# Will this change to a Trainium2 kernel pass its check?

The kernel runs 3 model parts in a row (pythia, gemma, granited) on the 8 cores of one Trainium2 chip. It is written with Tile and Bass and kept as a source tree under src/, which a build step joins into one file. The check builds it, runs it in the instruction-level simulator with the race detector on, and compares the outputs with a reference. The source before the change passes.

## The change

~~~diff
--- a/src/common/stream.py
+++ b/src/common/stream.py
@@ -17,20 +17,20 @@
         self.ring.rotate(-n)
         return lanes
     @contextmanager
-    def section(self, name, before_dma=lambda: None):
+    def section(self, name):
         done = {}
         with self.tc.tile_critical(name=name, done=done) as section:
-            yield Section(self, done, section, before_dma)
+            yield Section(self, done, section)
         self.seen.append(section)
-    def follow(self, owner, loads, holds=None):
-        return LoadList(self, owner, loads, holds)
+    def follow(self, owner, loads):
+        return LoadList(self, owner, loads)
     def load(self, queue, out, in_):
         self.seen.append(queue.dma_start(out=out, in_=in_).ins)
     def hold_section(self, section, inst, why):
         behind(self.tc, section, inst.ins, why)
 class Section:
-    def __init__(self, stream, done, critical, before_dma):
-        self.stream, self.done, self.critical, self.before_dma = stream, done, critical, before_dma
+    def __init__(self, stream, done, critical):
+        self.stream, self.done, self.critical = stream, done, critical
         self.count, self.paced, self.turn = {}, None, 0
     def issue(self, load):
         sp, last = self.stream.nc.sync, {}
@@ -44,7 +44,6 @@
             if load.pace:
                 lane = self.paced[self.turn % load.pace]
                 self.turn += 1
-            self.before_dma()
             if load.pace and lane in self.count:
                 sp.wait_ge(lane, self.count[lane])
             sp.dma_start(out=out, in_=in_).then_inc(lane, 16)
@@ -53,35 +52,30 @@
             self.done.setdefault((lane, count), []).extend(load.tiles)
         return last
 class LoadList:
-    def __init__(self, stream, owner, loads, holds):
-        self.stream, self.owner, self.loads, self.holds = stream, owner, iter(loads), holds or {}
-        self.signals = stream.tc.alloc_semaphore(f"{owner}_signals") if holds else None
-        self.tiles, self.last_dma = {}, {}
-        self.queued = self.issued = self.given = self.newest_used = 0
+    def __init__(self, stream, owner, loads):
+        self.stream, self.owner, self.loads = stream, owner, iter(loads)
+        self.tiles, self.bursts = {}, 0
+        self.signals, self.given = None, 0
+    def issue(self, name, loads, signals=0):
+        with self.stream.section(f"{self.owner}_{name}") as section:
+            if signals:
+                self.stream.nc.sync.wait_ge(self.signals, signals)
+            for load in loads:
+                section.issue(load)
+        self.tiles.update((load.key, load.tiles[0]) for load in loads)
+        return section.critical
     def until(self, key):
         loads = []
         while not loads or loads[-1].key != key:
-            load = next(self.loads)
-            loads.append(load)
-            self.queued += len(load.moves)
-            self.tiles[load.key], self.last_dma[load.key] = load.tiles[0], self.queued - 1
-        name = key if isinstance(key, str) else "_".join(map(str, key))
-        with self.stream.section(f"{self.owner}_{name}", self.hold_next) as section:
-            for load in loads:
-                section.issue(load)
-        return section.critical
-    def __getitem__(self, key):
-        self.newest_used = max(self.newest_used, self.last_dma[key])
-        return self.tiles[key]
-    def hold_next(self):
-        if self.issued in self.holds:
-            self.stream.nc.sync.wait_ge(self.signals, self.holds[self.issued])
-        self.issued += 1
+            loads.append(next(self.loads))
+        return self.issue(key if isinstance(key, str) else "_".join(map(str, key)), loads)
+    def burst(self, n):
+        self.bursts += 1
+        self.issue(f"burst{self.bursts}", [next(self.loads) for _ in range(n)], self.given)
     def signal(self, engine):
-        if not self.holds:
-            return
+        self.signals = self.signals or self.stream.tc.alloc_semaphore(f"{self.owner}_signals")
         engine.nop().then_inc(self.signals, 1)
         self.given += 1
-        for dma, signals in self.holds.items():
-            assert signals != self.given or dma > self.newest_used, (dma, signals)
+    def __getitem__(self, key):
+        return self.tiles[key]
 
--- a/src/gemma/plan.py
+++ b/src/gemma/plan.py
@@ -13,7 +13,7 @@
     "kv_all": area(161.5, 4, "p_out", "g_mid"),
     "x_rows": area(165.5, 2.25, "p_out", "g_mid"),
     "tables": area(167.75, 4, "p_out", "g_mid"),
-    "sums": area(171.75, 2.75, "p_out", "r0d"),
+    "sums": area(171.75, 2.75, "p_out", "r2b"),
     "w_gu0": area(0, 27, "g_attn", "g_mid"),
     "recv_o": area(27, 18, "g_attn", "g_mid"),
     "part_o": area(45, 9, "g_attn", "g_mid"),
@@ -25,24 +25,24 @@
     "act": area(145.5, 2, "g_attn", "g_up"),
     "a_work": area(174.5, 14, "g_attn", "g_mid"),
     "q_work": area(188.5, 8.5, "g_attn", "g_mid"),
-    "small": area(198.5, 8.25, "g_attn", "r0d"),
-    "hid0": area(152.5, 4.5, "g_mid", "r0a"),
-    "hid1": area(157, 4.5, "g_mid", "r0c"),
+    "small": area(198.5, 8.25, "g_attn", "r2b"),
+    "hid0": area(152.5, 4.5, "g_mid", "r0b"),
+    "hid1": area(157, 4.5, "g_mid", "r1d"),
     "w_gu1": area(77.5, 27, "g_up"),
     "w_gu2": area(27, 27, "g_up"),
-    "w_down0": area(0, 13.5, "g_up", "r0c"),
-    "w_down1": area(13.5, 13.5, "g_up", "r0c"),
-    "w_down2": area(104.5, 13.5, "g_up", "r0c"),
-    "recv": area(54, 18, "g_down", "r0d"),
-    "part": area(27, 9, "g_down", "r0d"),
-    "o_mine": area(169.5, 2.25, "g_down", "r0d"),
-    "work": area(144.5, 3, "g_down", "r0d"),
+    "w_down0": area(0, 13.5, "g_up", "r1d"),
+    "w_down1": area(13.5, 13.5, "g_up", "r1d"),
+    "w_down2": area(104.5, 13.5, "g_up", "r1d"),
+    "recv": area(54, 18, "g_down", "r2b"),
+    "part": area(27, 9, "g_down", "r2b"),
+    "o_mine": area(169.5, 2.25, "g_down", "r2b"),
+    "work": area(144.5, 3, "g_down", "r2b"),
     "acc": banks(0, 4, "p_out", "g_down"),
     "turned": banks(4, 2, "p_out", "g_down"),
     "short": banks(6, 2, "p_out", "g_down"),
-    "acc_beside": banks(0, 2, "r0a", "r0d"),
-    "turned_beside": banks(2, 1, "r0a", "r0d"),
-    "short_beside": banks(3, 1, "r0a", "r0d"),
+    "acc_beside": banks(0, 2, "r0a", "r2b"),
+    "turned_beside": banks(2, 1, "r0a", "r2b"),
+    "short_beside": banks(3, 1, "r0a", "r2b"),
 }
 SCRATCH = {
     "q_work": {"junk": 1, "by_cos": 1, "by_sin": 1, "rotated": 4},
--- a/src/gemma/stage_down.py
+++ b/src/gemma/stage_down.py
@@ -50,7 +50,7 @@
     L.exchange.settle()
     L.open_window("end", first.tile)
     L.y = [first] + [Output(L, L.t[f"recv{c}"]) for c in range(NCH - 1)]
-SCRIPT = "D00 D01 D02 X00 D03 D04 D05 X01 D06 D07 X02 D10 D11 D12 X10 D13 S0 D14 N0 F0"
+SCRIPT = "D00 D01 D02 X00 D03 D04 D05 X01 D06 D07 X02 D10 D11 D12 X10 S0 D13 N0 F0"
 def table(L):
     step = lambda do: lambda *numbers: do(L, *numbers)
     return {
--- a/src/granited/layer.py
+++ b/src/granited/layer.py
@@ -2,18 +2,17 @@
 from src.common.names import ALU, F32, P
 from src.common.program import Layer
 from src.granited.config import B
-from src.granited.loads import HOLDS, LAST_OF, all_loads
+from src.granited.loads import all_loads
 from src.granited.plan import WINDOWS
 from src.granited.tables import Tables
 class Granited(Layer):
     def __init__(self, program):
         super().__init__(program, "granited", WINDOWS)
-        self.beside = "_beside"
     def psum(self):
-        return self.ring("products" + self.beside, [P, 512], F32)
+        return self.ring("products", [P, 512], F32)
     def gather(self, name, src, key=None, pattern=GATHER):
-        window = self.first if name in WINDOWS["first"].buffers else self.rest
-        window.gather(self.t[name][:], src, pattern, key)
+        window = next(w for w, spec in WINDOWS.items() if name in spec.buffers)
+        getattr(self, window).gather(self.t[name][:], src, pattern, key)
         return self.t[name]
     def source(self, tag, shape, dtype, align=32):
         self.exchange.settle_key(tag)
@@ -21,14 +20,11 @@
     def weight(self, l, tag, slot):
         n = {"q": 4, "v": 8, "o": 8, "d": 2}[tag]
         return self.w[l, f"{tag}{slot // n}"][:, slot % n]
-    def load(self, stage):
-        self.w.until(LAST_OF[stage])
     def load_early(self):
-        self.w = self.stream.follow("granited", all_loads(self), HOLDS)
-        self.load("g_up")
+        self.w = self.stream.follow("granited", all_loads(self))
+        self.w.until((0, "gu2"))
     def build_early(self):
-        self.load("g_down")
-        self.open_window("first")
+        self.open_window("gathers0")
         self.tables = Tables(self)
 def x_tile(xa, j):
     return xa[:, j // 2, B * (j % 2) : B * (j % 2) + B]
--- a/src/granited/loads.py
+++ b/src/granited/loads.py
@@ -3,9 +3,7 @@
 from src.common.weights import stacked
 from src.granited.config import LAYERS
 from src.granited.plan import PAGES, pages
-PACE = {(0, "k0"): 8, (0, "o0"): 7, (2, "kv"): 6}
-HOLDS = {}
-LAST_OF = {stage: [(l, key) for l, key, _ in pages(stage)][-1] for stage in PAGES}
+PACE = {(0, "k0"): 8, (0, "gu3"): 3}
 def layer_loads(ins, l):
     rows = {
         n: ins[n][l].rearrange("(r q t) n -> q r (t n)", r=8, t=4 if n == "w_down" else 2)
@@ -17,19 +15,20 @@
     k = ins["k_past"][l].rearrange("(i b) o (h s) e -> (b h) i (o s e)", i=2, h=8)
     v = ins["v_past"][l].rearrange("(w c) o (h s) e -> (c h) w (o s e)", c=2, h=64)
     o = stacked(ins["w_o"][l])
-    loads = {"kv": ((2, 8, 128), [(0, rows["w_k"]), (1, rows["w_v"])])}
+    loads = {"kv": ((2, 8, 128), [((0,), rows["w_k"]), ((1,), rows["w_v"])])}
     def cut(name, src, tiles, n, m, width):
         for i in range(tiles):
             part = src[:, n * i : n * (i + 1)]
             slices = [slice(a, a + m) for a in range(0, n, m)]
-            loads[f"{name}{i}"] = (n, width), [(s, part[:, s]) for s in slices]
-    cut("k", k, 2, 1, 1, 2048)
+            loads[f"{name}{i}"] = (n, width), [((s,), part[:, s]) for s in slices]
+    for n in range(2):
+        loads[f"k{n}"] = (1, 2048), [((slice(0, 1), c), k[:, n : n + 1, c]) for c in (slice(0, 1024), slice(1024, 2048))]
     cut("q", rows["w_q"], 2, 4, 2 if l else 4, 512)
     cut("v", v, 2, 8, 4 if l else 8, 256)
     cut("o", o, 2, 8, 4 if l else 8, 256)
     cut("d", rows["w_down"], 4, 2, 1, 1024)
     for n in range(8):
-        loads[f"gu{n}"] = (2, 1, 1024), [(m, rows[w][:, n : n + 1]) for m, w in ((0, "w_gate"), (1, "w_up"))]
+        loads[f"gu{n}"] = (2, 1, 1024), [((m,), rows[w][:, n : n + 1]) for m, w in ((0, "w_gate"), (1, "w_up"))]
     return loads
 def all_loads(L):
     pace, loads = None, [layer_loads(L.ins, l) for l in range(LAYERS)]
@@ -38,5 +37,5 @@
             pace = PACE.get((l, key)) or pace
             shape, moves = loads[l][key]
             t = L.place(f"{key}_{l}", [P, *shape], BF16)
-            yield Load((l, key), t, [(t[:, where], src) for where, src in moves], pace)
+            yield Load((l, key), t, [(t[(slice(None), *where)], src) for where, src in moves], pace)
 
--- a/src/granited/plan.py
+++ b/src/granited/plan.py
@@ -5,31 +5,28 @@
 AREAS = {
     "gathered0": area(76, 5, "g_down", "r1a"),
     "squares0": area(101.75, 0.5, "g_down", "r1a"),
-    "gathered1": area(54, 13, "r1a", "r2d"),
-    "squares1": area(67, 0.75, "r1a", "r2d"),
+    "gathered1": area(147.5, 5, "r1a", "r2a"),
+    "squares1": area(152.5, 0.5, "r1a", "r2a"),
+    "gathered2": area(0, 8, "r2a", "r2d"),
+    "squares2": area(8, 0.25, "r2a", "r2d"),
     "table32": area(103, 0.75, "g_down", "r2d"),
     "consts": area(138, 6.5, "g_down", "r2d"),
-    "kt0": area(85.5, 8.25, "r0a", "r2b"),
-    "kt1": area(147.5, 8.25, "r0c", "r1b"),
+    "kt": area(85.5, 8.25, "r0a", "r2b"),
     "small": area(36, 9, "r0a", "r2d"),
-    "products_beside": banks(4, 4, "r0a", "r0d"),
-    "keys_beside": banks(4, 4, "r0a", "r0d"),
-    "products": banks(0, 4, "r1a", "r2d"),
-    "keys": banks(4, 4, "r1a", "r2d"),
+    "products": banks(4, 4, "r0a", "r2d"),
+    "keys": banks(4, 4, "r0a", "r2d"),
 }
 PAGES = {
     "g_up": {0: "k0 147.5 k1 72 kv 118 q0 122 q1 161.5 v0 165.5 v1 174.5 o0 178.5 o1 182.5 gu0 186.5 gu1 190.5 gu2 194.5"},
     "g_down": {0: "gu3 45 gu4 49 gu5 93.75 gu6 97.75 gu7 126 d0 130 d1 134"},
-    "r0b": {0: "d2 72 d3 118", 1: "k0 122 k1 161.5 kv 81"},
-    "r0c": {1: "q0 165.5 q1 174.5 v0 178.5 v1 182.5"},
-    "r0d": {1: "o0 186.5 o1 190.5 gu0 194.5 gu1 45 gu2 49 gu3 93.75 gu4 97.75 gu5 126"},
-    "r1a": {
-        1: "gu6 130 gu7 134 d0 72 d1 118 d2 0 d3 4",
-        2: "k0 8 k1 12 kv 16 q0 20 q1 104.5 v0 108.5 v1 112.5 o0 27 o1 31 gu0 68 gu1 198.5 gu2 202.5 gu3 157 gu4 122 "
-           "gu5 161.5 gu6 169.5",
-    },
-    "r1b": {2: "gu7 81 d0 165.5 d1 174.5"},
-    "r1c": {2: "d2 178.5 d3 182.5"},
+    "r0b": {0: "d2 147.5 d3 72", 1: "k0 118 k1 122 kv 161.5 q0 81"},
+    "r0c": {1: "q1 165.5 v0 174.5 v1 178.5 o0 182.5"},
+    "r0d": {1: "o1 186.5 gu0 190.5 gu1 194.5 gu2 45 gu3 49 gu4 93.75 gu5 97.75 gu6 126"},
+    "r1a": {1: "gu7 130 d0 134 d1 72 d2 118 d3 122", 2: "k0 153"},
+    "r1b": {2: "k1 161.5 kv 81 q0 165.5"},
+    "r1c": {2: "q1 174.5 v0 178.5 v1 182.5 o0 186.5"},
+    "r1d": {2: "o1 190.5 gu0 194.5 gu1 45 gu2 49 gu3 93.75 gu4 97.75 gu5 126 gu6 130"},
+    "r2a": {2: "gu7 12 d0 16 d1 20 d2 104.5 d3 108.5"},
 }
 LAST_USE = {"k": "a", "kv": "a", "q": "a", "v": "b", "o": "b", "gu": "c", "d": "d"}
 def pages(stage):
@@ -45,10 +42,10 @@
         yield name, (gathered, [P, CORES, 4 * B if name.startswith("hid") else 2 * B])
         if name.startswith("x"):
             yield f"{name}_ss", (squares, [CORES, 2 * B])
-FIRST = dict(buffers("mix0 xm0 hid0 xa1", "gathered0", "squares0"))
-REST = {
-    **dict(buffers("mix1 xm1 hid1 xa2 mix2 xm2 hid2", "gathered1", "squares1")),
-    "last": ("gathered1", [B, CORES, 256]),
-}
-WINDOWS = {"first": Spec(FIRST, len(FIRST), counted=True), "rest": Spec(REST, len(REST))}
+WINDOWS = {}
+for n, names in enumerate(("mix0 xm0 hid0 xa1", "mix1 xm1 hid1 xa2", "mix2 xm2 hid2")):
+    found = dict(buffers(names, f"gathered{n}", f"squares{n}"))
+    if n == 2:
+        found["last"] = ("gathered2", [B, CORES, 256])
+    WINDOWS[f"gathers{n}"] = Spec(found, len(found), counted=True)
 
--- a/src/granited/project.py
+++ b/src/granited/project.py
@@ -3,13 +3,13 @@
 from src.common.pe import accumulate, copy_halves, grouped, product, transposes
 from src.granited.config import B, D, E, EPS, KTW, KV
 from src.granited.layer import pick_rows, x_tile
-def alloc_keys(L, l):
-    L.kt = L.place(f"kt{l % 2}", [128, 16, KTW], BF16)
+def alloc_keys(L):
+    L.kt = L.place("kt", [128, 16, KTW], BF16)
 def prep_keys(L, l, group):
     nc = L.nc
     dst = L.kt[:, :, 0:KV].rearrange("p b (h s) -> p b h s", s=32)
     for half, copy in ((0, nc.scalar.copy), (1, nc.vector.tensor_copy)):
-        ps = L.ring("keys" + L.beside, [128, 4, 16, 8], BF16)
+        ps = L.ring("keys", [128, 4, 16, 8], BF16)
         first = 8 * group + 4 * half
         transposes(nc, [
             (
--- a/src/granited/stage_decoder.py
+++ b/src/granited/stage_decoder.py
@@ -9,18 +9,17 @@
 from src.granited.residual import Residual, first_x, sum_squares
 LN_EXP, TANH = "natural_log_exp_and_others", "exp_and_others"
 ORDERS = (
-    "keys0 keys1 keys2 keys3 rope first kv q score Y0 r0b load soft D15 X11 turn mix tanh D16 D17 X12 D20 input "
-    "D21 out D22 D23 S1 N1 F1 X20 r0c load D24 gate_up D25 D26 ahead D27 X21 D30 D31 next0 D32 D33 X30 S2 N2 F2 "
-    "D34 D35 D36 D37 X31 r0d load Y1 down send next1 next2 next3 S3 N3 F3",
-    "r1a E Y2 Y3 rest load kv q r1b load score soft turn mix tanh out r1c load gate_up ahead next0 r1d down send "
-    "next1 next2 next3",
-    "r2a kv q r2b score soft turn mix tanh out r2c gate_up r2d down",
+    "signal L7 keys0 keys1 keys2 keys3 rope D14 first kv q score Y0 r0b soft D15 X11 turn mix L3 tanh D16 D17 X12 input "
+    "out L3 r0c D20 D21 S1 N1 F1 gate_up L4 r0d D22 D23 X20 D24 down ahead send L8 D25 next0 next1 next2 next3",
+    "r1a open1 kv q score r1b soft D26 turn mix L3 tanh D27 X21 D30 Y1 out L3 r1c D31 D32 gate_up L4 r1d D33 X30 D34 "
+    "S2 N2 F2 down ahead send L8 D35 D36 next0 next1 next2 next3 D37 X31 Y2",
+    "r2a open2 kv q score r2b soft turn mix L5 tanh S3 N3 F3 E out L3 r2c gate_up r2d down Y3",
 )
 def begin(L, y):
     L.arena.enter("r0a")
     L.tables.take_selections()
     L.nc.scalar.preload_act_table_set(LN_EXP)
-    alloc_keys(L, 0)
+    alloc_keys(L)
     L.tables.take_x(y)
     L.residual = Residual(L)
 def load_input(L):
@@ -32,25 +31,22 @@
 def send(L, l):
     L.xa, rows = L.residual.send(f"xa{l + 1}", L.y)
     L.sum_squares = lambda: sum_squares(L, rows)
-def ahead(L, l):
-    alloc_keys(L, l + 1)
+def ahead(L):
+    alloc_keys(L)
     L.nc.scalar.preload_act_table_set(LN_EXP)
-def enter(L, stage):
-    L.arena.enter(stage)
-    if stage == "r1a":
-        L.beside = ""
 def run(L, beside):
     for l in range(LAYERS):
+        stages = {f"r{l}{part}": (lambda stage: lambda: L.arena.enter(stage))(f"r{l}{part}") for part in "abcd"}
         run_script(ORDERS[l], {
-            **{f"r{l}{part}": (lambda stage: lambda: enter(L, stage))(f"r{l}{part}") for part in "abcd"},
-            "load": lambda: L.load(L.arena.stage),
+            **stages, **beside, "L": lambda n: L.w.burst(n), "signal": lambda: L.w.signal(L.nc.vector),
+            "open": lambda n: L.open_window(f"gathers{n}"),
             "keys": lambda n: prep_keys(L, l, n), "next": lambda n: prep_keys(L, l + 1, n),
-            "rope": lambda: L.tables.rope(L.psum()), "first": lambda: first_x(L), "rest": lambda: L.open_window("rest"),
+            "rope": lambda: L.tables.rope(L.psum()), "first": lambda: first_x(L),
             "kv": lambda: project_kv(L, l), "q": lambda: project_q(L, l), "score": lambda: scores(L, l),
             "soft": lambda: softmax(L, l), "turn": lambda: turn(L, l), "mix": lambda: mix(L, l),
             "tanh": lambda: L.nc.scalar.preload_act_table_set(TANH), "input": lambda: load_input(L),
-            "out": lambda: out(L, l), "gate_up": lambda: gate_up(L, l), "ahead": lambda: ahead(L, l),
-            "down": lambda: down(L, l), "send": lambda: send(L, l), **(beside if l < 2 else {}),
+            "out": lambda: out(L, l), "gate_up": lambda: gate_up(L, l), "ahead": lambda: ahead(L),
+            "down": lambda: down(L, l), "send": lambda: send(L, l),
         }, nc=L.nc)
     see_all(L.tc, L.nc.sync, [*L.stream.seen, *L.exchange.seen])
     finish(L, L.residual.last(L.y))
~~~

## Review

The diff rewrites LoadList in src/common/stream.py: burst waits on self.signals for the count given so far, and section loses before_dma. How does Section.issue pick its lanes and make the queue wait, and what does the critical section record as done?

~~~text
$ cat -n src/common/stream.py | sed -n '1,80p'
1	from collections import deque
2	from contextlib import contextmanager
3	from src.common.order import behind
4	LANES = 16
5	PACED = 8
6	class Load:
7	    def __init__(self, key, tiles, moves, pace=0):
8	        self.key, self.moves, self.pace = key, moves, pace
9	        self.tiles = tiles if isinstance(tiles, list) else [tiles]
10	class Stream:
11	    def __init__(self, tc):
12	        self.tc, self.nc = tc, tc.nc
13	        self.ring = deque(tc.alloc_semaphore(f"lane{n}") for n in range(LANES))
14	        self.seen = []
15	    def take(self, n):
16	        lanes = [self.ring[i] for i in range(n)]
17	        self.ring.rotate(-n)
18	        return lanes
19	    @contextmanager
20	    def section(self, name, before_dma=lambda: None):
21	        done = {}
22	        with self.tc.tile_critical(name=name, done=done) as section:
23	            yield Section(self, done, section, before_dma)
24	        self.seen.append(section)
25	    def follow(self, owner, loads, holds=None):
26	        return LoadList(self, owner, loads, holds)
27	    def load(self, queue, out, in_):
28	        self.seen.append(queue.dma_start(out=out, in_=in_).ins)
29	    def hold_section(self, section, inst, why):
30	        behind(self.tc, section, inst.ins, why)
31	class Section:
32	    def __init__(self, stream, done, critical, before_dma):
33	        self.stream, self.done, self.critical, self.before_dma = stream, done, critical, before_dma
34	        self.count, self.paced, self.turn = {}, None, 0
35	    def issue(self, load):
36	        sp, last = self.stream.nc.sync, {}
37	        if load.pace:
38	            self.paced = self.paced or self.stream.take(PACED)
39	        else:
40	            (lane,) = self.stream.take(1)
41	            if lane in self.count:
42	                sp.wait_ge(lane, self.count[lane])
43	        for out, in_ in load.moves:
44	            if load.pace:
45	                lane = self.paced[self.turn % load.pace]
46	                self.turn += 1
47	            self.before_dma()
48	            if load.pace and lane in self.count:
49	                sp.wait_ge(lane, self.count[lane])
50	            sp.dma_start(out=out, in_=in_).then_inc(lane, 16)
51	            self.count[lane] = last[lane] = self.count.get(lane, 0) + 16
52	        for lane, count in last.items():
53	            self.done.setdefault((lane, count), []).extend(load.tiles)
54	        return last
55	class LoadList:
56	    def __init__(self, stream, owner, loads, holds):
57	        self.stream, self.owner, self.loads, self.holds = stream, owner, iter(loads), holds or {}
58	        self.signals = stream.tc.alloc_semaphore(f"{owner}_signals") if holds else None
59	        self.tiles, self.last_dma = {}, {}
60	        self.queued = self.issued = self.given = self.newest_used = 0
61	    def until(self, key):
62	        loads = []
63	        while not loads or loads[-1].key != key:
64	            load = next(self.loads)
65	            loads.append(load)
66	            self.queued += len(load.moves)
67	            self.tiles[load.key], self.last_dma[load.key] = load.tiles[0], self.queued - 1
68	        name = key if isinstance(key, str) else "_".join(map(str, key))
69	        with self.stream.section(f"{self.owner}_{name}", self.hold_next) as section:
70	            for load in loads:
71	                section.issue(load)
72	        return section.critical
73	    def __getitem__(self, key):
74	        self.newest_used = max(self.newest_used, self.last_dma[key])
75	        return self.tiles[key]
76	    def hold_next(self):
77	        if self.issued in self.holds:
78	            self.stream.nc.sync.wait_ge(self.signals, self.holds[self.issued])
79	        self.issued += 1
80	    def signal(self, engine):
~~~

Lines 34 to 54 count lanes from zero in every section, and before_dma at line 47 is the hold hook; line 53 ties tiles to a lane and count. From the ORDERS hunk of the diff: which functions run behind the tokens, and what ends the run?

~~~text
$ cat -n src/granited/stage_decoder.py | sed -n '1,75p'
1	from src.common.handover import Output
2	from src.common.names import BF16
3	from src.common.order import run_script, see_all
4	from src.common.pe import copy_in_turn, transposes
5	from src.granited.attend import mix, scores, softmax, turn
6	from src.granited.config import B, LAYERS
7	from src.granited.mlp import down, gate_up, out_proj
8	from src.granited.project import alloc_keys, prep_keys, project_kv, project_q
9	from src.granited.residual import Residual, first_x, sum_squares
10	LN_EXP, TANH = "natural_log_exp_and_others", "exp_and_others"
11	ORDERS = (
12	    "keys0 keys1 keys2 keys3 rope first kv q score Y0 r0b load soft D15 X11 turn mix tanh D16 D17 X12 D20 input "
13	    "D21 out D22 D23 S1 N1 F1 X20 r0c load D24 gate_up D25 D26 ahead D27 X21 D30 D31 next0 D32 D33 X30 S2 N2 F2 "
14	    "D34 D35 D36 D37 X31 r0d load Y1 down send next1 next2 next3 S3 N3 F3",
15	    "r1a E Y2 Y3 rest load kv q r1b load score soft turn mix tanh out r1c load gate_up ahead next0 r1d down send "
16	    "next1 next2 next3",
17	    "r2a kv q r2b score soft turn mix tanh out r2c gate_up r2d down",
18	)
19	def begin(L, y):
20	    L.arena.enter("r0a")
21	    L.tables.take_selections()
22	    L.nc.scalar.preload_act_table_set(LN_EXP)
23	    alloc_keys(L, 0)
24	    L.tables.take_x(y)
25	    L.residual = Residual(L)
26	def load_input(L):
27	    L.tables.halve_gains()
28	    L.residual.load(L.tables.x_own)
29	def out(L, l):
30	    L.xm, rows = L.residual.send(f"xm{l}", out_proj(L, l))
31	    L.sum_squares = lambda: sum_squares(L, rows)
32	def send(L, l):
33	    L.xa, rows = L.residual.send(f"xa{l + 1}", L.y)
34	    L.sum_squares = lambda: sum_squares(L, rows)
35	def ahead(L, l):
36	    alloc_keys(L, l + 1)
37	    L.nc.scalar.preload_act_table_set(LN_EXP)
38	def enter(L, stage):
39	    L.arena.enter(stage)
40	    if stage == "r1a":
41	        L.beside = ""
42	def run(L, beside):
43	    for l in range(LAYERS):
44	        run_script(ORDERS[l], {
45	            **{f"r{l}{part}": (lambda stage: lambda: enter(L, stage))(f"r{l}{part}") for part in "abcd"},
46	            "load": lambda: L.load(L.arena.stage),
47	            "keys": lambda n: prep_keys(L, l, n), "next": lambda n: prep_keys(L, l + 1, n),
48	            "rope": lambda: L.tables.rope(L.psum()), "first": lambda: first_x(L), "rest": lambda: L.open_window("rest"),
49	            "kv": lambda: project_kv(L, l), "q": lambda: project_q(L, l), "score": lambda: scores(L, l),
50	            "soft": lambda: softmax(L, l), "turn": lambda: turn(L, l), "mix": lambda: mix(L, l),
51	            "tanh": lambda: L.nc.scalar.preload_act_table_set(TANH), "input": lambda: load_input(L),
52	            "out": lambda: out(L, l), "gate_up": lambda: gate_up(L, l), "ahead": lambda: ahead(L, l),
53	            "down": lambda: down(L, l), "send": lambda: send(L, l), **(beside if l < 2 else {}),
54	        }, nc=L.nc)
55	    see_all(L.tc, L.nc.sync, [*L.stream.seen, *L.exchange.seen])
56	    finish(L, L.residual.last(L.y))
57	def finish(L, res):
58	    nc = L.nc
59	    o = L.small("osb", [B, 128, 2], BF16)
60	    for t in range(2):
61	        ps = L.ring("products", [B, 128], BF16)
62	        transposes(nc, [(ps[:], res[:, 32 * t : 32 * t + 32])], L.ident[:])
63	        copy_in_turn(nc, t + 1)(o[:, :, t], ps[:])
64	    y = Output(L, L.gather("last", o[:].rearrange("b q t -> b (q t)"), "o"))
65	    y.store(slice(None), y.tile[:].rearrange("b r n -> b (r n)"), by_all=True, queue=nc.scalar)
~~~

The lines of stream.py settle how lanes are counted and nothing about the windows. The diff turns the two windows first and rest into three counted Spec windows and moves the gathers of layers 1 and 2 to other areas; granited/layer.py gathers through them. Where does src/common/exchange.py tell counted windows apart, and who increments and waits on their semaphores?

~~~text
$ cat -n src/common/exchange.py | sed -n '1,80p'
1	from typing import NamedTuple
2	import concourse.bass as bass
3	from concourse.libnrt import PhysicalAddress, get_dma_mask_from_physical, logical_to_physical_core_id
4	from src.common.names import CORES, ENG, GROUP
5	from src.common.order import no_dep
6	GATHER = "R p f -> S p R f"
7	SCATTER = "R p S f -> S p R f"
8	RING = 56
9	IN_FLIGHT = 6
10	DMA_ENGINES = 16
11	class Spec(NamedTuple):
12	    buffers: dict
13	    arrivals: int
14	    counted: bool = False
15	    @property
16	    def slots(self):
17	        return self.arrivals + (IN_FLIGHT if self.counted else 0)
18	class Exchange:
19	    def __init__(self, tc):
20	        self.tc, self.nc = tc, tc.nc
21	        self.sent = []
22	        self.seen = []
23	        self.windows = 0
24	    def open(self, name, buffers, slots, counted=False):
25	        self.windows += 1
26	        return Window(self, name, buffers, slots, counted)
27	    def settle(self, left=0):
28	        while len(self.sent) > left:
29	            self.wait_sent(0)
30	    def settle_key(self, key):
31	        for i in reversed(range(len(self.sent))):
32	            if self.sent[i][4] == key:
33	                self.wait_sent(i)
34	    def wait_sent(self, i):
35	        window, slot, n, source, _ = self.sent.pop(i)
36	        window.cc.wait_inc(slot, n, acquire_for_writing=[source], block_collective=True)
37	        window.free_sent.append(slot)
38	class Window:
39	    def __init__(self, exchange, name, buffers, slots, counted):
40	        self.exchange, self.counted = exchange, counted
41	        every = [b[:] for b in buffers]
42	        sems = RING if exchange.windows == 1 else slots
43	        with exchange.tc.collective(replica_groups=GROUP, sems=sems, shared_outs=every, stream=name) as cc:
44	            cc.wait_entry_barrier(synchronizes=every)
45	        self.cc, self.free, self.free_sent = cc, list(cc.sems)[-slots:], []
46	    def slot(self):
47	        return self.free.pop(0)
48	    def sent_slot(self):
49	        if not self.counted:
50	            return None
51	        self.exchange.settle(IN_FLIGHT - 1)
52	        return self.free_sent.pop() if self.free_sent else self.slot()
53	    def gather(self, out, in_, pattern, key=None, **sizes):
54	        self._broadcast("repeat", out, in_, pattern, key, sizes)
55	    def scatter(self, out, in_, pattern, key=None, **sizes):
56	        self._broadcast("rearrange", out, in_, pattern, key, sizes)
57	    def _broadcast(self, form, out, in_, pattern, key, sizes):
58	        sent, recv = self.sent_slot(), self.slot()
59	        inc = self.cc.remote_dma_broadcast_einops(
60	            out, in_, remote_sem=recv, local_sem=sent, sizes=sizes or None, **{form: pattern}
61	        )
62	        self.exchange.seen.append(self.cc.wait_inc(recv, inc, acquire=[out]).ins)
63	        if self.counted:
64	            n = self.exchange.nc.gpsimd.remote_dma_broadcast_local_sem_inc
65	            self.exchange.sent.append((self, sent, n, in_, key))
66	        else:
67	            self.exchange.seen.append(self.cc.last_trigger.ins)
68	    def send(self, moves_of, engines, out, source, arrivals, key=None):
69	        sent, recv = self.sent_slot(), self.slot()
70	        ends = set()
71	        for arm in self.exchange.tc.SwitchCoreId([ENG.Pool], n=128):
72	            rank = arm.logical % CORES
73	            moves = moves_of(rank)
74	            self.cc.remote_dma_fused(transfers_to(arm, moves, recv.sem, engines), local_sem=sent)
75	            ends.add(len(moves) * engines)
76	            if arrivals(rank):
77	                self.cc.wait_inc(recv, arrivals(rank), acquire=[out])
78	        (end,) = ends
79	        self.exchange.sent.append((self, sent, end, source, key))
80	    def to_pair(self, halves, mine):
~~~

exchange.py lines 62 to 67 show the split: a counted gather is listed in sent, an uncounted one records its trigger in seen. Opened hazards: final sends never awaited at the finish of stage_decoder.py lines 55 to 65, reused sources, window memory, burst signals, lane reuse, and placement. Which lines settle sends, open windows, or wait on them?

~~~text
$ grep -rnE 'settle|open_window|counted|exchange\.(open|seen|sent)|\.source\(|gather\(|signal|hold_section|see_all|beside|EXIT|last_trigger' src
src/pythia/stage_out.py:31:    L.open_window("out_window", L.y.tile)
src/schedule.py:49:    decoder.run(granited, beside=gemma_down.table(gemma))
src/gemma/layer.py:10:        self.rotary, self.beside = [], ""
src/gemma/layer.py:20:        return self.ring("acc" + self.beside, shape, F32)
src/gemma/layer.py:22:        return self.ring("turned" + self.beside, shape, dtype)
src/gemma/layer.py:24:        return self.ring("short" + self.beside, shape, F32)
src/gemma/layer.py:29:        self.open_window("pair")
src/gemma/plan.py:43:    "acc_beside": banks(0, 2, "r0a", "r0d"),
src/gemma/plan.py:44:    "turned_beside": banks(2, 1, "r0a", "r0d"),
src/gemma/plan.py:45:    "short_beside": banks(3, 1, "r0a", "r0d"),
src/gemma/plan.py:59:    }, arrivals=2 * NCH, counted=True),
src/gemma/plan.py:63:    }, arrivals=3 * NCH, counted=True),
src/gemma/plan.py:64:    "end": Spec({f"recv{c}": ("recv", [P, CORES, DS]) for c in range(NCH)}, sum(map(len, PIECES)) + NCH, counted=True),
src/gemma/stage_attention.py:43:    L.open_window("rows")
src/gemma/stage_down.py:12:        L.exchange.settle_key(("part", c - 2))
src/gemma/stage_down.py:50:    L.exchange.settle()
src/gemma/stage_down.py:51:    L.open_window("end", first.tile)
src/gemma/stage_down.py:58:        "F": step(finish), "Y": step(store), "E": L.exchange.settle,
src/gemma/stage_down.py:62:    L.beside = "_beside"
src/gemma/stage_up.py:61:    L.stream.hold_section(section, L.x1t_ready[1], "leave the DMA engines to the exchanges of the first chunks")
src/gemma/oproj.py:14:        L.exchange.settle_key(("part_o", c - 2))
src/gemma/oproj.py:82:    L.exchange.settle_key(("x1t", c - 3))
src/gemma/oproj.py:89:    L.rows.gather(L.h2T[:, c], L.x1t[c][:], GATHER, ("x1t", c))
src/common/stream.py:29:    def hold_section(self, section, inst, why):
src/common/stream.py:58:        self.signals = stream.tc.alloc_semaphore(f"{owner}_signals") if holds else None
src/common/stream.py:78:            self.stream.nc.sync.wait_ge(self.signals, self.holds[self.issued])
src/common/stream.py:80:    def signal(self, engine):
src/common/stream.py:83:        engine.nop().then_inc(self.signals, 1)
src/common/stream.py:85:        for dma, signals in self.holds.items():
src/common/stream.py:86:            assert signals != self.given or dma > self.newest_used, (dma, signals)
src/common/order.py:22:def see_all(tc, engine, done):
src/common/rows.py:32:    def gather(self, window, out, mine):
src/common/rows.py:33:        window.gather(out, mine, "R (b i) f -> S (R i) b f", b=CORES)
src/common/columns.py:30:            "g": lambda k: [chunk.region.gather() for chunk in of(k)],
src/common/columns.py:39:    def gather(self):
src/common/columns.py:41:        columns.window.gather(self.every.rearrange("p (r c) -> p r c", c=c), self.mine[:, 0:c], GATHER)
src/common/exchange.py:14:    counted: bool = False
src/common/exchange.py:17:        return self.arrivals + (IN_FLIGHT if self.counted else 0)
src/common/exchange.py:24:    def open(self, name, buffers, slots, counted=False):
src/common/exchange.py:26:        return Window(self, name, buffers, slots, counted)
(84 lines in all)
~~~

The list was cut before granited, but gemma/stage_down.py line 58 maps E to L.exchange.settle, and the new ORDERS place E once, before the out of layer 2, so no full settle behind the later counted gathers has been seen yet. Which lines of granited gather, take sources or place rings?

~~~text
$ grep -rnE 'L\.gather\(|settle|L\.source\(|def (ring|small|place|open_window|gather|source)|\.small\(|\.ring\(|self\.(gather|source)\(|arena\.enter' src/granited
src/granited/layer.py:13:        return self.ring("products" + self.beside, [P, 512], F32)
src/granited/layer.py:14:    def gather(self, name, src, key=None, pattern=GATHER):
src/granited/layer.py:18:    def source(self, tag, shape, dtype, align=32):
src/granited/layer.py:19:        self.exchange.settle_key(tag)
src/granited/layer.py:20:        return self.small(tag, shape, dtype, align=align)
src/granited/layer.py:36:    junk = L.small("junk", [128, 32], F32)
src/granited/mlp.py:17:    st = L.small("stm", [128, 8], F32)
src/granited/mlp.py:23:    th = L.small("th", [128, 128], F32)
src/granited/mlp.py:25:    ga = L.small("ga", [128, 128], F32)
src/granited/mlp.py:27:    hid = L.small("hid", [128, 128], BF16)
src/granited/mlp.py:29:    ht = L.source("ht", [128, 128], BF16, DMA_ALIGN)
src/granited/mlp.py:32:    L.hid = L.gather(f"hid{l}", ht[:], "ht")
src/granited/project.py:12:        ps = L.ring("keys" + L.beside, [128, 4, 16, 8], BF16)
src/granited/project.py:24:    st = L.small("st", [128, 8], F32)
src/granited/project.py:25:    lr = L.small("lr", [128, 32], F32)
src/granited/project.py:26:    L.r = L.small("r", [128, 32], F32)
src/granited/project.py:27:    L.kvs = L.small("kvs", [128, 128], BF16)
src/granited/project.py:37:    qt = L.small("qt", [128, 64], BF16)
src/granited/attend.py:13:    st = L.small("st2", [128, 8], F32)
src/granited/attend.py:15:    p = L.p = L.small("p", [128, KTW], BF16)
src/granited/attend.py:19:    diag = L.diag = L.small("diag", [128, 128], BF16)
src/granited/attend.py:21:    hotp = L.hotp = L.small("hotp", [128, 32], BF16)
src/granited/attend.py:59:def gather_mix(L, l, mx):
src/granited/attend.py:61:    mt = L.source("mt", [128, 2, B], BF16, DMA_ALIGN)
src/granited/attend.py:62:    part = L.small("part", [64, 128], F32)
src/granited/attend.py:73:    L.mix = L.gather(f"mix{l}", mt[:].rearrange("p t b -> p (t b)"), "mt")
src/granited/stage_decoder.py:20:    L.arena.enter("r0a")
src/granited/stage_decoder.py:39:    L.arena.enter(stage)
src/granited/stage_decoder.py:59:    o = L.small("osb", [B, 128, 2], BF16)
src/granited/stage_decoder.py:61:        ps = L.ring("products", [B, 128], BF16)
src/granited/stage_decoder.py:64:    y = Output(L, L.gather("last", o[:].rearrange("b q t -> b (q t)"), "o"))
src/granited/residual.py:16:        self.gx = L.small("gx", [128, 64], F32, bufs=2)
src/granited/residual.py:28:        self.x = L.small("resid", [128, 64], F32, bufs=2)
src/granited/residual.py:33:        pay = L.source("pay", [128, 64], BF16, DMA_ALIGN)
src/granited/residual.py:41:        got = L.gather(name, pay[:], "pay")
src/granited/residual.py:42:        x = L.small("resid", [128, 64], F32, bufs=2)
src/granited/residual.py:46:        sq = L.small("sq", [128, 64], BF16)
src/granited/residual.py:50:        row = L.source("row", [1, 2 * B], BF16)
src/granited/residual.py:53:        got_ss = L.gather(name + "_ss", row[:], "row", ONE_ROW)
src/granited/residual.py:58:        out = self.L.small("lastx", [128, 64], BF16)
(42 lines in all)
~~~

A counted send that is not awaited may matter at the end or at a reused semaphore. Where does lib/concourse define any check on outstanding collective sends?

~~~text
$ grep -rnE 'acquire_for_writing|block_collective|local_sem|never waited|not waited|outstanding|unwaited|without a wait' lib/concourse
(library or docs, not printed)
~~~

The pattern pointed to lib/concourse/open_sends.py lines 2, 167 and 654 to 656, a build check on sends with a local semaphore. In src/granited, residual.py lines 41 and 53, mlp.py line 32 and stage_decoder.py line 64 gather after the single E. When does that check refuse a kernel: for any open send at the end, or only for some?

~~~text
$ cat -n lib/concourse/open_sends.py | sed -n '610,670p'
(library or docs, not printed)
~~~

The grep of src/granited showed settle_key at layer.py:19 and no other settle, with 40 of its 42 lines printed. Whether the last sends are awaited may depend on the code that runs after decoder.run in src/schedule.py, or on Output.store and the program. Which lines in src settle, wait for sends or close the kernel?

~~~text
$ grep -rnE 'settle|wait_sent|def (open_window|store|finish|small|ring)|exchange\.open|\.seen|critical_wait|decoder\.run|drain|end_kernel|barrier' src
src/pythia/norm.py:5:def finish(L, i, var, scale):
src/schedule.py:49:    decoder.run(granited, beside=gemma_down.table(gemma))
src/gemma/stage_down.py:12:        L.exchange.settle_key(("part", c - 2))
src/gemma/stage_down.py:42:def finish(L, c):
src/gemma/stage_down.py:45:def store(L, c):
src/gemma/stage_down.py:50:    L.exchange.settle()
src/gemma/stage_down.py:58:        "F": step(finish), "Y": step(store), "E": L.exchange.settle,
src/gemma/oproj.py:14:        L.exchange.settle_key(("part_o", c - 2))
src/gemma/oproj.py:82:    L.exchange.settle_key(("x1t", c - 3))
src/common/handover.py:10:    def store(self, where, in_, by_all=False, queue=None):
src/common/arena.py:73:    def ring(self, area, shape, dtype=F32):
src/common/stream.py:14:        self.seen = []
src/common/stream.py:24:        self.seen.append(section)
src/common/stream.py:28:        self.seen.append(queue.dma_start(out=out, in_=in_).ins)
src/common/exchange.py:22:        self.seen = []
src/common/exchange.py:27:    def settle(self, left=0):
src/common/exchange.py:29:            self.wait_sent(0)
src/common/exchange.py:30:    def settle_key(self, key):
src/common/exchange.py:33:                self.wait_sent(i)
src/common/exchange.py:34:    def wait_sent(self, i):
src/common/exchange.py:44:            cc.wait_entry_barrier(synchronizes=every)
src/common/exchange.py:51:        self.exchange.settle(IN_FLIGHT - 1)
src/common/exchange.py:62:        self.exchange.seen.append(self.cc.wait_inc(recv, inc, acquire=[out]).ins)
src/common/exchange.py:67:            self.exchange.seen.append(self.cc.last_trigger.ins)
src/common/exchange.py:87:        for signal in self.cc.barrier_signals:
src/common/exchange.py:88:            no_dep(self.exchange.tc, reader.ins, signal, "the arrival comes after the entry barrier")
src/common/program.py:44:    def small(self, name, shape, dtype, bufs=1, align=32):
src/common/program.py:46:    def open_window(self, name, *others):
src/common/program.py:51:        setattr(self, name, self.exchange.open(f"{self.owner}_{name}", tiles, spec.slots, spec.counted))
src/granited/layer.py:19:        self.exchange.settle_key(tag)
src/granited/stage_decoder.py:55:    see_all(L.tc, L.nc.sync, [*L.stream.seen, *L.exchange.seen])
src/granited/stage_decoder.py:57:def finish(L, res):
~~~

The refusal text at lines 653 to 659 is about a reset of the descriptor rings while a send that counts on its own local_sem may still read them, where some path has no wait by GpSimd for the completion count. In the new ORDERS, E is the one full settle, and open1 and open2 come ahead of it. What does the head of the same file say about where resets stand?

~~~text
$ cat -n lib/concourse/open_sends.py | sed -n '1,75p'
(library or docs, not printed)
~~~

The head says the rule concerns ring resets under sends that count on a kernel semaphore, and line 43 has a kind for the send that comes first in a block, since Bacc may reset before it. The sends after E in layer 2 are xm2, its sum row, hid2 and last, with no full settle after them. Which docs lines treat local_sem, collective slots taken from a ring, and the kernel end?

~~~text
$ grep -rnE 'local_sem|REBASE|[Cc]ollective slot|sems=|end of the (kernel|context|program)|shared_outs|wait_entry_barrier|stream=' docs
(library or docs, not printed)
~~~

02-tile.md line 319 says that a Sync dependency from add_manual_dep and the strict all-engine barrier both leave the completion of a send with local_sem unawaited; it refers to TileCollectiveContext. Slots and kernel end stay open. Which lines of lib/concourse/tile_rust.pyi say how slots pass between collectives, and what happens at the end?

~~~text
$ grep -rnE 'local_sem|slot|sems|stream|at the end|context.s end|kernel.s end|on exit|send'"'"'?s? ' lib/concourse/tile_rust.pyi
(library or docs, not printed)
~~~

The pyi lines name take_collective_slots and settle neither slot passing nor the end; slot passing remains open. An earlier search pointed to lib/concourse/bass_interp.py line 5491, where check_outstanding_dma is used. What does the simulator do at the end with transfers that no wait has covered, as the counted sends after E would be?

~~~text
$ cat -n lib/concourse/bass_interp.py | sed -n '5462,5535p'
(library or docs, not printed)
~~~

check_program_end, lines 5479 to 5492 of bass_interp.py, is there to raise for a DMA increment that no engine of the core waited for; it asks the race detector for this if there is one and check_outstanding_dma is set. The src grep shows all settle calls, and none follows finish. Slot passing between windows and the arena's rules were not read and stay open. Does the check report the unawaited end as a semaphore race?

## Verdict

1. The change makes all granited windows counted, moves E (settle, stage_down.py:58) from layer 1 to layer 2 before out, and adds bursts and new areas. 2. Before, the rest window was uncounted: exchange.py:66-67 put its trigger in seen, and at a ring reset Tile waits for its own completion semaphores (open_sends.py:2). 3. Now exchange.py:63-65 lists each send in sent, and wait_sent (34-37) has to be called to wait. 4. The grep for settle over src shows the calls: settle_key in oproj.py:14, 82, stage_down.py:12 and layer.py:19, and settle in stage_down.py:50, 58 and exchange.py:51. After E come xm2, its sum row, hid2 and last. Exchange.py:51 waits only down to five open sends, and these are four. Stage_decoder.py:55-65 has no settle. 5. The heaviest risk: see_all covers only seen, so these local increments reach the program end unawaited. With the race detector on and check_outstanding_dma set, the check at bass_interp.py:5479-5492 is there to raise on such increments. The outcome is likely a semaphore race. 6. Source reuse is closed by layer.py:19 for pay, row, ht and mt. 7. Bank overlap is closed by the plan hunks: gemma uses banks 0 to 3 and granited 4 to 7 in r0a to r2b. 8. Still open: slots of a new window, since exchange.py:42-45 was not followed into Tile; ring resets under open sends at open1 and open2; the burst order of the Sync queue; and the arena's rule for overlaps. These are weighed as less likely to fire.

Forecast: semaphore race.

## The check

~~~text
tile_stack_pythia_gemma_granited.py: 50 modules, 2461 lines
E   concourse.bass_interp.WorkerRaceCondition: Worker process crashed during simulation: 1 (exit code 1), 2 (exit code 1), 4 (exit code 1), 5 (exit code 1), 6 (exit code 1), 7 (exit code 1), 8 (exit code 1)
E   Worker 1 raised bass_rust.SemaphoreRace: Pool (I-15838) clears semaphore 140:collective_20_88 from 64 to 0 but is not ordered after these increments of it, which may then land after it:
E     Pool (I-9266) (incremented it to 64)
E   (The other workers' errors are in this exception's `raised`, and on stderr.)
1 failed
~~~

## Finding the cause

The check reported a semaphore race, where Pool instruction I-15838 clears collective_20_88 from 64 while I-9266's increments may still land. What does check.log print on these two instructions?

~~~text
$ grep -rnE 'I-15838|I-9266|collective_[0-9]+_|SemaphoreRace|source line|src/' check.log
30:bass_rust.SemaphoreRace: Pool (I-15838) clears semaphore 140:collective_20_88 from 64 to 0 but is not ordered after these increments of it, which may then land after it:
45:bass_rust.SemaphoreRace: Pool (I-15838) clears semaphore 140:collective_20_88 from 64 to 0 but is not ordered after these increments of it, which may then land after it:
60:bass_rust.SemaphoreRace: Pool (I-15838) clears semaphore 140:collective_20_88 from 64 to 0 but is not ordered after these increments of it, which may then land after it:
75:bass_rust.SemaphoreRace: Pool (I-15838) clears semaphore 140:collective_20_88 from 64 to 0 but is not ordered after these increments of it, which may then land after it:
90:bass_rust.SemaphoreRace: Pool (I-15838) clears semaphore 140:collective_20_88 from 64 to 0 but is not ordered after these increments of it, which may then land after it:
105:bass_rust.SemaphoreRace: Pool (I-15838) clears semaphore 140:collective_20_88 from 64 to 0 but is not ordered after these increments of it, which may then land after it:
120:bass_rust.SemaphoreRace: Pool (I-15838) clears semaphore 140:collective_20_88 from 64 to 0 but is not ordered after these increments of it, which may then land after it:
136:E   Worker 1 raised bass_rust.SemaphoreRace: Pool (I-15838) clears semaphore 140:collective_20_88 from 64 to 0 but is not ordered after these increments of it, which may then land after it:
137:E     Pool (I-9266) (incremented it to 64)
~~~

The message names semaphore 140:collective_20_88, a collective slot, and a clear by Pool. How slots pass from one collective to the next was left open in the review. Which lines of lib/concourse/tile.py take collective slots, clear them, or say what must be awaited before a slot is cleared?

~~~text
$ grep -rnE 'take_collective_slots|collective_wait_slots|clear.*(slot|sem)|slot.*clear|local_sem|kept|keep_sem|last_trigger' lib/concourse/tile.py
(library or docs, not printed)
~~~

The log did not show in the matched lines whether the clear is the program end or a slot reuse; it repeats the clear by I-15838, and line 137 names the increment by I-9266. The tile.py list pointed to lines 627 to 670 and 738 to 796 on local_sem slots and waits. What do lines 625 to 700 say about the reuse and clearing of a local_sem slot?

~~~text
$ cat -n lib/concourse/tile.py | sed -n '622,700p'
(library or docs, not printed)
~~~

The matched log lines gave the same clear for the workers and no time. The traceback around line 30 may show whether the clear ran inside the program or in its closing stretch. What stands in check.log ahead of the message?

~~~text
$ cat -n check.log | sed -n '1,47p'
1	INFO:   [cond-exclusive-waw] 11 predicated DRAM writes, 0 Sync edges downgraded to NoSync
2	INFO:   [tile-sched] seeded slot tags at schedule_block entry: 341
3	INFO: coresim phase load the stock activation tables: 0.35s wall, 0.35s cpu in this process
4	INFO: coresim shared blob: 0.10GiB/core x 8 cores = 0.79GiB (poisoned at alloc) less 0.13GiB of inputs used in place; top mems: pythia_w_up=0.01GiB, pythia_w_down=0.01GiB, granited_w_up=0.01GiB, granited_w_gate=0.01GiB, granited_w_down=0.01GiB, gemma_w_up=0.00GiB, gemma_w_gate=0.00GiB, gemma_w_down=0.00GiB; the run needs 0.7GiB (extra 0.0GiB), 0.7GiB fits
5	INFO: coresim phase allocate and poison shared mems (128 mems): 0.16s wall, 0.81s cpu in this process
6	INFO: forking 8 workers as a tree
7	Worker: 1, cores: [0]
8	Worker: 2, cores: [1]
9	Worker: 3, cores: [2]
10	Worker: 4, cores: [3]
11	Worker: 5, cores: [4]
12	Worker: 6, cores: [5]
13	Worker: 7, cores: [6]
14	Worker: 8, cores: [7]
15	INFO: coresim phase fork 8 workers: 0.12s wall, 0.10s cpu in this process
16	INFO: coresim phase copy 0.5 GB of inputs into 8 cores (0.1 GB used in place): 0.06s wall, 0.22s cpu in this process
17	Worker 6 failed:
30	bass_rust.SemaphoreRace: Pool (I-15838) clears semaphore 140:collective_20_88 from 64 to 0 but is not ordered after these increments of it, which may then land after it:
32	Worker 7 failed:
45	bass_rust.SemaphoreRace: Pool (I-15838) clears semaphore 140:collective_20_88 from 64 to 0 but is not ordered after these increments of it, which may then land after it:
47	Worker 8 failed:
~~~

common/program.py lines 44 to 51 were pointed to by the grep for open_window, and gemma/plan.py holds the arrival counts of gemma's windows. How does open_window hand the slots to exchange.open?

~~~text
$ cat -n src/common/program.py | sed -n '1,60p'
1	from src.common.arena import DMA_ALIGN, Arena, Places
2	from src.common.consts import Consts
3	from src.common.exchange import Exchange
4	from src.common.names import BF16
5	from src.common.stream import Stream
6	class Program:
7	    def __init__(self, tc, ins, outs, stages, plans):
8	        self.tc, self.nc, self.ins, self.outs = tc, tc.nc, ins, dict(zip(plans, outs))
9	        self.arena = Arena(tc, stages, plans)
10	        self.ranks = {}
11	    def __enter__(self):
12	        self.arena.__enter__()
13	        self.places = Places(self.arena, "shared")
14	        self.exchange, self.stream = Exchange(self.tc), Stream(self.tc)
15	        self.consts = Consts(self.places, self.nc)
16	        return self
17	    def __exit__(self, *args):
18	        self.arena.__exit__(*args)
19	    def rank_on(self, engine):
20	        if engine not in self.ranks:
21	            self.ranks[engine] = getattr(self.nc, engine).partition_id()
22	        return self.ranks[engine]
23	    def inputs(self, layer):
24	        return {k[len(layer) + 1 :]: v for k, v in self.ins.items() if k.startswith(layer + "_")}
25	class Layer(Places):
26	    def __init__(self, program, owner, windows):
27	        super().__init__(program.arena, owner)
28	        self.program, self.tc, self.nc, self.windows = program, program.tc, program.nc, windows
29	        self.ins, self.out = program.inputs(owner), program.outs[owner]
30	        self.exchange, self.stream, self.consts = program.exchange, program.stream, program.consts
31	        self.ident = program.consts.ident
32	        self.t = {}
33	    def __getattr__(self, name):
34	        if name in self.__dict__.get("t", ()):
35	            return self.t[name]
36	        raise AttributeError(name)
37	    def load_early(self):
38	        pass
39	    def build_early(self):
40	        pass
41	    def tile(self, name, shape, dtype, area=None, at=0):
42	        self.t[name] = self.place(area, shape, dtype, at) if area else self.small(name, shape, dtype)
43	        return self.t[name]
44	    def small(self, name, shape, dtype, bufs=1, align=32):
45	        return self.shelf("small").tile(name, shape, dtype, bufs, align)
46	    def open_window(self, name, *others):
47	        spec = self.windows[name]
48	        for buffer, (area, shape) in spec.buffers.items():
49	            self.t[buffer] = self.shelf(area).tile(buffer, shape, BF16, align=DMA_ALIGN)
50	        tiles = [*(self.t[buffer] for buffer in spec.buffers), *others]
51	        setattr(self, name, self.exchange.open(f"{self.owner}_{name}", tiles, spec.slots, spec.counted))
~~~

Lines 655 to 661 of tile.py require an executed wait for everything sent on a local_sem slot before the next REBASE, and that a slot's last wait execute; the log carries no time of the clear, so end versus reuse stays likely only. src/common/order.py line 22 defines see_all. What does it order?

~~~text
$ cat -n src/common/order.py | sed -n '1,60p'
1	from contextlib import nullcontext
2	from concourse import mybir
3	def run_script(script, table, *args, bulk=iter(()), nc=None):
4	    for word in script.split():
5	        if word.isdigit():
6	            for _ in range(int(word)):
7	                next(bulk, None)
8	            continue
9	        cut = next(n for n in (len(word) - 1, len(word) - 2, len(word)) if word[:n] in table)
10	        name, digits = word[:cut], word[cut:]
11	        numbers = [int(digits)] if digits.startswith("-") else map(int, digits)
12	        with nc.named_scope(word) if nc else nullcontext():
13	            table[name](*args, *numbers)
14	    for _ in bulk:
15	        pass
16	def no_dep(tc, later, earlier, why):
17	    tc.declare_no_dep(later, earlier, reason=why)
18	def behind(tc, later, earlier, why):
19	    tc.add_manual_dep(
20	        later, earlier.name, mybir.DependencyInfo(mybir.DependencyClass.Sync, mybir.DependencyReason.DATA), reason=why
21	    )
22	def see_all(tc, engine, done):
23	    nop = engine.nop()
24	    for ins in done:
25	        behind(tc, nop.ins, ins, "wait here, not at the exit")
~~~

src/schedule.py line 49 was named by the earlier grep as the caller of decoder.run. What follows decoder.run there, and does any later step send on the exchange?

~~~text
$ cat -n src/schedule.py | sed -n '1,60p'
1	from src.common.arena import area
2	from src.common.program import Layer
3	from src.gemma import stage_attention as gemma_attention
4	from src.gemma import stage_down as gemma_down
5	from src.gemma import stage_up as gemma_up
6	from src.gemma.layer import Gemma
7	from src.gemma.tables import spread_gain_a
8	from src.granited import stage_decoder as decoder
9	from src.granited.layer import Granited
10	from src.pythia import stage_attention as pythia_attention
11	from src.pythia import stage_norm as pythia_norm
12	from src.pythia import stage_out as pythia_out
13	from src.pythia.config import NT
14	from src.pythia.plan import WINDOWS
15	STAGES = "p_norm p_attn p_up p_out g_attn g_mid g_up g_down r0a r0b r0c r0d r1a r1b r1c r1d r2a r2b r2c r2d".split()
16	SHARED = {
17	    "consts": area(206.75, 1, "p_norm", "r2d"),
18	    "y0": area(77.5, 20, "p_out", "g_attn"),
19	    "y1": area(81, 4.5, "g_down", "r0a"),
20	}
21	def run(program):
22	    enter = program.arena.enter
23	    pythia, gemma, granited = Layer(program, "pythia", WINDOWS), Gemma(program), Granited(program)
24	    pythia_norm.run(pythia)
25	    enter("p_attn")
26	    pythia_attention.run(pythia)
27	    enter("p_up")
28	    pythia_attention.run_up(pythia)
29	    enter("p_out")
30	    pythia_out.load_residual(pythia)
31	    gemma.load_early()
32	    pythia_out.begin(pythia)
33	    gemma.build_early()
34	    for i in range(NT):
35	        pythia_out.run_tile(pythia, i)
36	        if i == 0:
37	            spread_gain_a(gemma)
38	    enter("g_attn")
39	    gemma_attention.run(gemma, pythia.y)
40	    enter("g_up")
41	    gemma_up.load(gemma)
42	    granited.load_early()
43	    gemma_up.run(gemma)
44	    enter("g_down")
45	    gemma_down.begin(gemma)
46	    granited.build_early()
47	    gemma_down.run(gemma)
48	    decoder.begin(granited, gemma.y[0])
49	    decoder.run(granited, beside=gemma_down.table(gemma))
~~~

Lines 22 to 25 of order.py show that see_all waits on a nop for instructions in seen, which holds no counted send, and schedule.py line 49 is the last line of run, so no later step sends. The question for this run is whether a settle at the end of finish orders the clear behind the increments.

The message names Pool I-15838, which clears semaphore 140 (collective_20_88) from 64 and is not ordered after the increment by Pool I-9266. The new plan makes every granited window counted=True, so exchange.py:63-65 lists each gather's local slot in sent, and the wait on it is traced in wait_sent (34-37). After the last E, layer 2 sends xm2, its sum row, hid2 and last. Exchange.py:51 lets five sends stay open, and after E no full settle comes in run or finish in stage_decoder.py, nor in schedule.py after line 49. The old rest window was not counted, so its gathers had no local slot (exchange.py:49-50). Likely the clear is the one of the kernel's end, and tile.py:655-661 requires an executed last wait on such a slot. The line that set it off is likely the WINDOWS line in granited/plan.py.

~~~diff
--- a/src/granited/stage_decoder.py
+++ b/src/granited/stage_decoder.py
@@ -59,4 +59,5 @@
         copy_in_turn(nc, t + 1)(o[:, :, t], ps[:])
     y = Output(L, L.gather("last", o[:].rearrange("b q t -> b (q t)"), "o"))
     y.store(slice(None), y.tile[:].rearrange("b r n -> b (r n)"), by_all=True, queue=nc.scalar)
+    L.exchange.settle()
 
~~~

The semaphore race on collective_20_88 is likely gone, because Pool executes waits for the four open sends before the closing clear. If nothing else in the change is wrong, the check likely passes. A slot of a reopened ring or a burst is the likely source of any further failure.

~~~text
tile_stack_pythia_gemma_granited.py: 50 modules, 2462 lines
Relative error of output 0 in the simulator: 3.907e-03
Relative error of output 1 in the simulator: 6.517e-03
Relative error of output 2 in the simulator: 7.697e-03
1 passed
~~~

## Why

The change makes every granited window in granited/plan.py counted. In exchange.py a counted gather takes a local slot and is listed in sent; its wait is traced in wait_sent. After E in layer 2 come the gathers xm2, its sum row, hid2 and last, and no full settle follows them. The run raised SemaphoreRace: Pool (I-15838) clears collective_20_88 from 64, not ordered after the increment by Pool (I-9266). With L.exchange.settle() added at the end of finish in stage_decoder.py and nothing else altered, the check passed. The runs do not isolate which gather I-9266 is, nor whether the clear belongs to the kernel's end. In these runs, counted sends with no full settle behind the last of them failed, while the source before the change and the patched version, each with one there, passed.

Read before the verdict: src/common/stream.py:1-80, src/granited/stage_decoder.py:1-75, src/common/exchange.py:1-80, lib/concourse/open_sends.py:610-670, lib/concourse/open_sends.py:1-75, lib/concourse/bass_interp.py:5462-5535.
